# Will this change to a Trainium2 kernel pass its check?

The kernel runs 3 model parts in a row (starcoder3, gmlpb, pe) on the 8 cores of one Trainium2 chip. It is written with Tile and Bass and kept as a source tree under src/, which a build step joins into one file. The check builds it, runs it in the instruction-level simulator with the race detector on, and compares the outputs with a reference. The source before the change passes.

## The change

~~~diff
--- a/src/gmlpb/layer.py
+++ b/src/gmlpb/layer.py
@@ -21,10 +21,10 @@
 def buffers(k, b):
     m = k.mem
     return [m[f"gm_{name}"][:] for name in (f"h{b}0", f"h{b}1", f"allstats{b}", f"zr{b}0", f"zr{b}1")]
-def block(k, b, x, meet, late):
+def block(k, b, x, meet, low, high):
     m = k.mem
     rows.stats(k, b, x)
-    k.rest.fill("gm_norm")
+    k.rest.fill(f"gm_norm{b}")
     rows.turn(k, b, x)
     for half in range(2):
         meet.gather(m[f"gm_h{b}{half}"][:], m[f"gm_h_own{half}"][:], "R q b t -> S q b R t")
@@ -32,21 +32,24 @@
         down.send(k, meet, "low", range(TILES, TILES + 1))
     rows.add_bias(k, b, x)
     positions.constants(k, b)
-    k.rest.fill("gm_h")
+    if b:
+        k.rest.sums(5)
+    k.rest.fill(f"gm_h{b}")
     features.gates(k, b)
     stats, all_ = m["gm_stats"][:].rearrange("p t s -> p (t s)"), m[f"gm_allstats{b}"][:]
     meet.gather(all_.rearrange("p c t s -> p c (t s)"), stats, "R p f -> S p R f")
     if b:
-        late()
+        high.send(meet)
+    else:
+        k.rest.send(meet, range(1))
     features.values(k, b)
     pe_layer.early_loads(k, ("qkv", "o")[b], f"gm_allstats{b}")
-    if b == 0:
-        down.last_low_rows(k, 3)
-        late()
     if b:
         enter.tables(k)
         k.rest.fill("gm_stats1")
     else:
+        down.last_low_rows(k, 3)
+        low.send(meet)
         for half in range(2):
             positions.transpose(k, 1, half)
             k.rest.fill(f"gm_stats0{half}")
@@ -54,15 +57,18 @@
     features.mix(k, b)
     features.send(k, b, meet)
     k.rest.fill(f"gm_parts{b}")
+    if b == 0:
+        k.sends.hold(["gm_zr01"])
+        k.rest.send(meet, range(1, 2))
 def run(k):
     rows_ = lambda t: k.mem["sc_y0" if t < TILES else "sc_y0_last"][16 * t : 16 * t + 16, :]
-    low = Output(k, "y0_low", rows_, 512, k.outs[0][:, 0:512], range(TILES + 1))
-    outs = buffers(k, 0) + buffers(k, 1) + [k.mem[f"sc_low_recv{TILES}"][:]] + k.rest.buffers(range(2)) + [low.all[:]]
-    with meeting(k, outs, n=len(outs) - 1, phases=2, roots=1) as meet:
-        block(k, 0, lambda: k.mem["sc_y0"][0:ROWS, :], meet, lambda: low.send(meet))
+    low, high = Output(k, "y0_low", rows_, 512, k.outs[0][:, 0:512], range(TILES + 1)), k.rest.output(range(2))
+    outs = buffers(k, 0) + buffers(k, 1) + [k.mem[f"sc_low_recv{TILES}"][:]] + k.rest.buffers(range(2))
+    with meeting(k, outs + [low.all[:], high.all[:]], phases=2, roots=2) as meet:
+        block(k, 0, lambda: k.mem["sc_y0"][0:ROWS, :], meet, low, high)
         meet.phase_over()
         pe_layer.early_loads(k, "tables", "gm_zr01")
         rows.collect(k, 0, "gm_x")
-        block(k, 1, lambda: k.mem["gm_x"][:], meet, lambda: k.rest.send(meet, range(2)))
-    return low
+        block(k, 1, lambda: k.mem["gm_x"][:], meet, low, high)
+    return [low, high]
 
--- a/src/pe/attend.py
+++ b/src/pe/attend.py
@@ -33,10 +33,10 @@
         if i == 2:
             scaled.append(scale(k, 0))
         t, one = divmod(i - HEADS - 2, HEADS)
-        if extra and i >= 7:
+        if extra:
             others = [lambda mixed, work=extra.pop(0): work(banks)]
         else:
-            others = [lambda mixed: idle(k, (5, 4, 3, 3, 2)[min(i, 4)], banks)]
+            others = [lambda mixed: idle(k, 3 if i < 4 else 2, banks)]
         return ([lambda mixed: project(t, one, mixed)] if 0 <= t < TILES else []) + others
     def mixed_out(t):
         return m["pe_mix"][:, P * t : P * t + P], k.bank(OUT)[:, 0:P]
--- a/src/pe/layer.py
+++ b/src/pe/layer.py
@@ -11,8 +11,9 @@
     k.stream.hold([behind])
     k.stream.send([{"tables": loads.tables, "qkv": loads.w_qkv, "o": lambda k: loads.weights(k, "o")}[name](k)])
 def late_loads(k):
+    k.stream.hold(["pe_h1"])
     k.stream.send([loads.repeated(k, "pe_scales", ("ls_a", "ls_m")), loads.repeated(k, "pe_bias", ("b_o", "b_down"))])
-    k.stream.send([loads.weights(k, "down"), loads.weights(k, "up")])
+    k.stream.send([loads.weights(k, "up")] + loads.w_down(k))
 def send_parts(k, meet, pieces):
     for t, j in pieces:
         meet.scatter_rows((k.mem[f"pe_recv{t}{j}"][:], k.mem[f"pe_part{t}{j}"][:]))
@@ -25,7 +26,7 @@
     halves = [m[f"pe_out{j}"] for j in range(COLS)]
     y2 = LastOutput(k, halves, lambda t, cols: m[f"pe_y{cols.start // 512}"][16 * t : 16 * t + 16, :], k.outs[2], range(TILES))
     recv = [m[f"pe_recv{t}{j}"][:] for t in range(TILES) for j in range(COLS)]
-    high = [k.rest.output(range(2))] + [k.rest.output(range(t, t + 1)) for t in range(2, 5)]
+    high = [k.rest.output(range(t, t + 1)) for t in range(2, 5)]
     roots = [one.all[:] for one in (y1, *high)] + [half[:] for half in halves]
     outs = [m[f"pe_h{i}"][:] for i in range(2)] + recv + [m[f"pe_h2{i}"][:] for i in range(2)] + roots
     n = len(outs) + len(recv) + 2
@@ -39,19 +40,16 @@
         y1.send(meet)
         k.rest.fill("pe_h")
         late_loads(k)
-        k.rest.sums(5)
         for one in (*before, y1):
             one.write()
         qkv.run(k)
         table(k, ACT.Exp)
+        attend.run(k, k.rest.pieces(3))
         k.rest.send(meet, range(4, 5))
+        send_parts(k, meet, [(t, j) for t in range(TILES) for j in range(COLS)])
+        k.rest.sums(5)
+        k.sends.hold([f"pe_recv{TILES - 1}{COLS - 1}"])
         high[0].send(meet)
-        attend.run(k, k.rest.pieces(3))
-        send_parts(k, meet, [(t, j) for t in range(TILES) for j in range(COLS)])
-        k.rest.sums(2)
-        k.sends.hold([f"pe_recv{TILES - 1}{COLS - 1}"])
-        high[1].send(meet)
-        high[0].write()
         owned.base(k, 0, lambda cols: m["gm_y"][0:48, :])
         warm(k, 6, "pe_parts")
         with section(k, "pe_mid"):
@@ -67,11 +65,11 @@
         meet.phase_over()
         with section(k, "pe_scale"):
             owned.scale(k, 1)
-        for one in high[2:]:
+        for one in high[1:]:
             one.send(meet)
         owned.base(k, 1, lambda cols: m["pe_x4"][:, cols])
         warm(k, 18, "pe_h2")
-        for one in high[1:]:
+        for one in high:
             one.write()
         with section(k, "pe_mlp"):
             banks, parts = Ring([0, 1, 2, 3]), Parts(k, Ring([4, 5, 6, 7]))
--- a/src/pe/loads.py
+++ b/src/pe/loads.py
@@ -13,6 +13,10 @@
     return "pe_wqkv", [(out[:, :, P * i : P * i + P], tiles(k.ins[f"pe_w_{name}"])) for i, name in enumerate("qkv")]
 def weights(k, name):
     return f"pe_w{name}", [(k.mem[f"pe_w{name}"][:], tiles(k.ins[f"pe_w_{name}"]))]
+def w_down(k):
+    w, half = tiles(k.ins["pe_w_down"]), [k.mem[f"pe_wdown{i}"] for i in range(2)]
+    n = half[0].shape[1]
+    return [(f"pe_wdown{i}", [(half[i][:], w[:, n * i : n * i + n, :])]) for i in range(2)]
 def tables(k):
     out = k.mem["pe_rot_raw"]
     return "pe_rot_raw", [(out[:, i], k.ins["pe_" + n].rearrange("(i p) d -> p i d", p=P)) for i, n in enumerate(("cos", "sin"))]
--- a/src/pe/mlp.py
+++ b/src/pe/mlp.py
@@ -22,6 +22,6 @@
     for j in range(COLS):
         for t in range(TILES):
             cols = slice(512 * j, 512 * j + 512)
-            pairs = [(m["pe_hid"][:, b, P * t : P * t + P], m["pe_wdown"][:, b, cols]) for b in range(UP_BLOCKS)]
+            pairs = [(m["pe_hid"][:, b, P * t : P * t + P], m[f"pe_wdown{b // 2}"][:, b % 2, cols]) for b in range(UP_BLOCKS)]
             parts.group(f"pe_part{t}{j}", m[f"pe_part{t}{j}"][:], pairs, ready)
 
--- a/src/pe/owned.py
+++ b/src/pe/owned.py
@@ -14,9 +14,10 @@
             cols = slice(512 * j, 512 * j + 512)
             k.DVE.mark(k.dve.tensor_tensor(m["pe_x4"][:, cols], before(cols), m["pe_bias"][:, which, cols], OP.add))
 def scale(k, which):
-    w = k.mem[("pe_wo", "pe_wdown")[which]]
-    for b in range(w.shape[1]):
-        point = k.DVE.mark(k.dve.tensor_tensor(w[:, b, :], w[:, b, :], k.mem["pe_scales"][:, which, :], OP.mult))
+    for name in (["pe_wo"], ["pe_wdown0", "pe_wdown1"])[which]:
+        w = k.mem[name]
+        for b in range(w.shape[1]):
+            point = k.DVE.mark(k.dve.tensor_tensor(w[:, b, :], w[:, b, :], k.mem["pe_scales"][:, which, :], OP.mult))
     return point
 def collect_piece(k, j, out, banks):
     m, bank, cols = k.mem, banks.take(k.PE), slice(512 * j, 512 * j + 512)
--- a/src/pe/plan.py
+++ b/src/pe/plan.py
@@ -1,14 +1,15 @@
 from src.common.kern import BF16, F32
 from src.pe.config import COLS, HALF, KT, ROWS, TILES, TOKENS, UP_BLOCKS, WIDTH
-from src.starcoder3.plan import RA, RB, RC, RD, RE, RF, SLOT
+from src.starcoder3.plan import RA, RB, RC, RD, SLOT
 def place(k, places):
     at, s = k.mem.place, places["att"]
     at("pe_wqkv", [128, KT, 384], BF16, RC, ("gm_1", "pe_in"))
     at("pe_wo", [128, 1, WIDTH], BF16, RC + 2 * SLOT, ("gm_1", "pe_att"))
-    at("pe_wup", [128, KT, 512], BF16, RE + 8192, ("pe_in", "pe_mlp"))
-    at("pe_wdown", [128, UP_BLOCKS, WIDTH], BF16, RF, ("pe_in", "pe_mlp"))
-    at("pe_scales", [128, 2, WIDTH], BF16, RF + 8192, ("pe_att", "pe_mlp"))
-    at("pe_bias", [ROWS, 2, WIDTH], BF16, RF + 12288, ("pe_att", "pe_mlp"))
+    at("pe_wup", [128, KT, 512], BF16, RD + 27648, ("pe_in", "pe_mlp"))
+    for i in range(2):
+        at(f"pe_wdown{i}", [128, UP_BLOCKS // 2, WIDTH], BF16, RB + 2 * i * SLOT + 1024, ("pe_in", "pe_mlp"))
+    at("pe_scales", [128, 2, WIDTH], BF16, RC + 3 * SLOT + 1024, ("pe_in", "pe_mlp"))
+    at("pe_bias", [ROWS, 2, WIDTH], BF16, RC + SLOT + 1024, ("pe_in", "pe_mlp"))
     at("pe_rot_raw", [128, 2, TILES, 32], BF16, RC + 2 * SLOT + 4096, ("gm_1", "pe_in"))
     at("pe_rot_wide", [128, 2, TILES, 128], BF16, RC + 2 * SLOT + 4480, ("gm_1", "pe_in"))
     at("pe_cos", [128, TOKENS], BF16, RC + 4 * SLOT, ("gm_1", "pe_in"))
@@ -35,10 +36,10 @@
             at(f"pe_part{t}{j}", [128, 512], BF16, RA + 12800 + 2048 * t + 1024 * j, ("pe_att", "pe_mlp"))
             at(f"pe_recv{t}{j}", [128, 512], BF16, RA + 18944 + 2048 * t + 1024 * j, ("pe_in", "pe_mlp"))
     at("pe_x4", [ROWS, WIDTH], F32, RA + 25088, ("pe_mid", "pe_mlp"))
-    at("pe_n2", [ROWS, WIDTH], BF16, RD + 29696, ("pe_mid", "pe_mid"))
+    at("pe_n2", [ROWS, WIDTH], BF16, RA, ("pe_mid", "pe_mid"))
     at("pe_hid", [128, UP_BLOCKS, TOKENS], BF16, places["mix"] + 768, ("pe_mlp", "pe_mlp"))
     for j in range(COLS):
-        at(f"pe_y{j}", [ROWS, 512], BF16, RD + 31744 + 1024 * j, ("pe_mlp", "end"))
+        at(f"pe_y{j}", [ROWS, 512], BF16, RA + 2048 + 1024 * j, ("pe_mlp", "end"))
         at(f"pe_out{j}", [128, TILES, 512], BF16, RB + SLOT + 3072 * j, ("pe_in", "end"))
     assert COLS == 2
 
--- a/src/schedule.py
+++ b/src/schedule.py
@@ -16,8 +16,8 @@
     k.sends = Stream(k, "pool", k.pool, 0)
     with k.tc.manual_schedule():
         program(k)
-GAPS = {"low0": 1, "low1": 1, "gm_norm": 2, "gm_h": 3, "gm_stats00": 1, "gm_stats01": 1, "gm_stats1": 2}
-GAPS |= {"gm_parts0": 2, "gm_parts1": 2, "pe_norm": 2, "pe_h": 3}
+GAPS = {"low0": 1, "low1": 1, "gm_norm0": 2, "gm_h0": 3, "gm_stats00": 1, "gm_stats01": 1, "gm_parts0": 2}
+GAPS |= {"gm_norm1": 2, "gm_h1": 1, "gm_stats1": 2, "gm_parts1": 2, "pe_norm": 2, "pe_h": 2}
 def program(k):
     k.rest = Rest(k, GAPS)
     setup.identity(k)
@@ -25,6 +25,5 @@
     layer.queries(k)
     layer.attention(k)
     layer.mlp(k)
-    low = gm_layer.run(k)
-    pe_layer.run(k, [low])
+    pe_layer.run(k, gm_layer.run(k))
 
--- a/src/starcoder3/plan.py
+++ b/src/starcoder3/plan.py
@@ -30,7 +30,7 @@
         at(f"sc_recv{t}", [128, WIDTH], BF16, RC + SLOT * t, ("sc_att", "sc_collectA"))
         at(f"sc_low_part{t}", [128, 512], BF16, RB + SLOT * t, ("sc_upB", "gm_0"))
         at(f"sc_low_recv{t}", [128, 512], BF16, RC + SLOT * t, ("sc_upA", "gm_0"))
-        at(f"sc_high_part{t}", [128, 512 * (COLS - 1)], BF16, RB + SLOT * t + 1024, ("gm_0", "gm_1" if t < 2 else "pe_in"))
+        at(f"sc_high_part{t}", [128, 512 * (COLS - 1)], BF16, RB + SLOT * t + 1024, ("gm_0", "gm_1" if t < 3 else "pe_att"))
         at(f"sc_high_recv{t}", [128, 512 * (COLS - 1)], BF16, RD + 5120 * t, ("gm_0" if t < 2 else "pe_in", "end"))
     at("sc_affine", [128, 4, KT], F32, places["end"] + 2560, ("start", "sc_upA"))
     at("vec_rows1", [128, 128], BF16, places["end"] + 2944, ("start", "sc_upA"))
@@ -49,7 +49,7 @@
     for b in range(UP_BLOCKS):
         base, first = (RE, "sc_att") if b < 3 else (RF, "sc_upA")
         at(f"sc_wdlow{b}", [128, 512], BF16, base + SLOT * (b % 3), (first, "gm_0"))
-        at(f"sc_wdhigh{b}", [128, WIDTH - 512], BF16, base + SLOT * (b % 3) + 1024, (first, "gm_1"))
+        at(f"sc_wdhigh{b}", [128, WIDTH - 512], BF16, base + SLOT * (b % 3) + 1024, (first, "pe_att"))
 def first_norm(at):
     at("sc_x_0", [ROWS, WIDTH // 2], BF16, RC, ("start", "sc_ln1"))
     at("sc_x_1", [ROWS, WIDTH // 2], BF16, RB + 4 * SLOT, ("start", "sc_ln1"))
--- a/src/starcoder3/rest.py
+++ b/src/starcoder3/rest.py
@@ -35,9 +35,13 @@
             banks.over(k)
         self.summed = steps.stop
     def pieces(self, n):
-        steps = range(self.summed, self.summed + n)
-        self.summed = steps.stop
-        return [lambda banks, i=i: down.high_rows(self.k, (A, B)[i // PIECES], 1 + i % PIECES, banks) for i in steps]
+        groups, parts = range(self.made, self.made + n), []
+        self.made = groups.stop
+        def piece(banks, g):
+            if not parts:
+                parts.append(Parts(self.k, banks, ("act",)))
+            down.group(self.k, parts[0], g // PIECES, 1 + g % PIECES)
+        return [lambda banks, g=g: piece(banks, g) for g in groups]
     def output(self, tiles):
         k = self.k
         chunk = A if tiles.start < B.first else B
~~~

## Review

The diff rewrites pieces() in src/starcoder3/rest.py and calls k.rest.sums(5), send and output at new places in src/gmlpb/layer.py and src/pe/layer.py. This look is to find how Rest counts groups made and steps summed, what each of fill, sums, send and output reads or writes, and which tiles they name.

~~~text
$ cat -n src/starcoder3/rest.py | sed -n '1,60p'
1	from src.common.arena import BANKS
2	from src.common.order import Ring, section
3	from src.common.parts import Parts
4	from src.common.root import Output
5	from src.starcoder3 import down
6	from src.starcoder3.config import A, B, COLS, TILES
7	PIECES = COLS - 1
8	class Rest:
9	    def __init__(self, k, gaps):
10	        self.k, self.gaps, self.made, self.sent, self.summed, self.turn = k, gaps, 0, 0, 0, 0
11	    def fill(self, gap):
12	        k, groups = self.k, range(self.made, min(self.made + self.gaps[gap], PIECES * TILES))
13	        if not groups:
14	            return
15	        self.turn += 1
16	        with section(k, f"sc_rest{self.turn}"):
17	            parts = Parts(k, Ring(BANKS["rest"]), ("act",))
18	            for g in groups:
19	                down.group(k, parts, g // PIECES, 1 + g % PIECES)
20	            parts.banks.over(k)
21	        self.made = groups.stop
22	    def buffers(self, tiles):
23	        return [self.k.mem[f"sc_high_recv{t}"][:] for t in tiles]
24	    def send(self, meet, tiles):
25	        assert tiles.stop * PIECES <= self.made
26	        down.send(self.k, meet, "high", tiles)
27	        self.sent = tiles.stop
28	    def sums(self, n):
29	        k, steps = self.k, range(self.summed, self.summed + n)
30	        assert self.sent >= (A.n if steps.stop <= PIECES else TILES)
31	        with section(k, f"sc_sums{self.summed}"):
32	            banks = Ring(BANKS["rest"])
33	            for i in steps:
34	                down.high_rows(k, (A, B)[i // PIECES], 1 + i % PIECES, banks)
35	            banks.over(k)
36	        self.summed = steps.stop
37	    def pieces(self, n):
38	        steps = range(self.summed, self.summed + n)
39	        self.summed = steps.stop
40	        return [lambda banks, i=i: down.high_rows(self.k, (A, B)[i // PIECES], 1 + i % PIECES, banks) for i in steps]
41	    def output(self, tiles):
42	        k = self.k
43	        chunk = A if tiles.start < B.first else B
44	        def rows(t):
45	            first = 16 * (t - chunk.first)
46	            return k.mem[f"sc_x1{chunk.name}"][first : first + 16, 512:]
47	        out = k.outs[0][128 * tiles.start : 128 * tiles.stop, 512:]
48	        return Output(k, f"y0_high{tiles.start}", rows, 512 * PIECES, out, tiles)
~~~

src/starcoder3/rest.py lines 12-40 showed that fill makes groups through Parts and down.group, while sums calls down.high_rows behind an assertion on sent. The pieces hunk now calls down.group instead. From these calls into down, this look asks which tiles group, send and high_rows read and write, and what waits they place.

~~~text
$ cat -n src/starcoder3/down.py | sed -n '1,70p'
1	from src.common.collect import add_parts, picker, shifted
2	from src.common.kern import OP
3	from src.common.order import section
4	from src.starcoder3.config import A, B, CHUNKS, COLS, P, ROWS, TILES, UP_BLOCKS
5	def group(k, parts, t, j):
6	    m, chunk = k.mem, A if t < B.first else B
7	    at, part, cols = P * (t - chunk.first), "high" if j else "low", slice(512 * max(0, j - 1), 512 * max(1, j))
8	    pairs = [(m[f"sc_hid{chunk.name}{b}"][:, at : at + P], m[f"sc_wd{part}{b}"][:, cols]) for b in range(UP_BLOCKS)]
9	    if j == 0:
10	        parts.group(f"sc_low_part{t}", m[f"sc_low_part{t}"][:], pairs)
11	    else:
12	        parts.group(f"sc_high_part{t}", m[f"sc_high_part{t}"][:, 512 * (j - 1) : 512 * j], pairs)
13	def send(k, meet, which, tiles):
14	    pairs = [(k.mem[f"sc_{which}_recv{t}"][:], k.mem[f"sc_{which}_part{t}"][:]) for t in tiles]
15	    for some in [[pair] for pair in pairs] if which == "low" else [pairs]:
16	        meet.scatter_rows(*some)
17	def low_rows(k, bank):
18	    m, cols, rows = k.mem, slice(0, 512), 16 * (TILES - 1)
19	    received = [m[f"sc_low_recv{t}"][:] for t in range(TILES - 1)]
20	    residual = [(shifted(k, c.rows, 16 * c.first, rows), m[f"sc_x1{c.name}"][:, cols]) for c in CHUNKS]
21	    psum, summed = add_parts(k, bank, received, rows, residual)
22	    k.DVE.wait(summed)
23	    return k.DVE.mark(k.dve.tensor_copy(m["sc_y0"][:], psum))
24	def last_low_rows(k, bank):
25	    m, first = k.mem, 16 * (TILES - 1)
26	    with section(k, "sc_low_last"):
27	        psum, w = k.bank(bank)[0:ROWS, :], shifted(k, B.rows, 16 * B.first, ROWS)
28	        k.pe.matmul(psum, picker(k, TILES - 1, ROWS), m[f"sc_low_recv{TILES - 1}"][:], start=True, stop=False)
29	        k.DVE.wait(k.PE.mark(k.pe.matmul(psum, w, m["sc_x1B"][:, 0:512], start=False, stop=True)))
30	        k.DVE.mark(k.dve.tensor_copy(m["sc_y0_last"][first:ROWS, :], psum[first:ROWS, :]))
31	def high_rows(k, chunk, j, banks):
32	    m, rows, cols, bank = k.mem, chunk.rows, slice(512 * j, 512 * j + 512), banks.take(k.PE)
33	    x1 = m[f"sc_x1{chunk.name}"]
34	    received = [m[f"sc_high_recv{t}"][:, 512 * (j - 1) : 512 * j] for t in chunk.tiles]
35	    psum, summed = add_parts(k, bank, received, rows, [])
36	    k.DVE.wait(summed)
37	    point = k.DVE.mark(k.dve.tensor_tensor(x1[:, cols], psum, x1[:, cols], OP.add))
38	    banks.free(point)
39	    return point
40	assert COLS == 6
~~~

src/starcoder3/down.py lines 7-12 showed that a piece now reads sc_hidA or sc_hidB and sc_wdhigh and writes sc_high_part, whereas high_rows at lines 31-39 read sc_high_recv. The plan hunk of src/starcoder3/plan.py sets how long sc_high_part and sc_wdhigh live. This look asks where those tiles and the constants RA to RF lie, and until which section each is kept.

~~~text
$ cat -n src/starcoder3/plan.py | sed -n '1,72p'
1	from src.common.kern import BF16, F32
2	from src.starcoder3.config import A, B, CHUNKS, COLS, HEADS, KT, P, PIECE, PIECES, ROWS, TILES, TOKENS, UP_BLOCKS, WIDTH
3	SLOT = 6144
4	RA, RB, RC, RD, RE, RF, S = 0, 31232, 61952, 92672, 129536, 147968, 166400
5	def place(k, s):
6	    at = k.mem.place
7	    weights(at)
8	    first_norm(at)
9	    for i, c in enumerate(CHUNKS):
10	        at(f"sc_x1{c.name}", [c.rows, WIDTH], BF16, s + 6144 * i, ("start", "end"))
11	    s += 12288
12	    at("sc_bias_kv", [4, P], BF16, s, ("start", "sc_kv"))
13	    places = {"bias0": s, "att": s + 4096, "mix": s + 16640, "h2own": s + 20480, "end": s + 24320}
14	    attention(at, places)
15	    for g in range(PIECES):
16	        at(f"sc_h2A_own{g}", [128, PIECE, A.rows], BF16, places["bias0"] + 2048 + 384 * g, ("sc_collectA", "sc_upA"))
17	        own = (places["h2own"] + 2560, places["end"] + 3200)[g // 2] + 576 * (g % 2)
18	        at(f"sc_h2B_own{g}", [128, PIECE, B.rows], BF16, own, ("sc_collectA", "sc_upA"))
19	        at(f"sc_h2A{g}", [128, 8, PIECE, A.rows], BF16, RA + 3200 * g, ("sc_collectA", "sc_upA"))
20	        at(f"sc_h2B{g}", [128, 8, PIECE, B.rows], BF16, RA + 12800 + 4608 * g, ("sc_collectA", "sc_upB"))
21	        at(f"sc_n2A{g}", [A.rows, P * PIECE], BF16, RB + 1536 * g, ("sc_collectA", "sc_collectA"))
22	        at(f"sc_n2B{g}", [B.rows, P * PIECE], BF16, RB + SLOT + 1536 * g, ("sc_collectA", "sc_upA"))
23	    at("sc_temp2", [128, PIECE * B.rows], F32, places["att"] + 11392, ("sc_collectA", "sc_upA"))
24	    for b in range(UP_BLOCKS):
25	        at(f"sc_hidA{b}", [128, 256], BF16, places["att"] + 512 * b, ("sc_upA", "gm_1"))
26	        at(f"sc_hidB{b}", [128, 384], BF16, places["att"] + 3072 + 768 * b, ("sc_upA", "pe_in"))
27	    for t in range(TILES):
28	        part = ("sc_collectA" if t == 4 else "sc_att", "sc_att" if t < 2 else "sc_collectA")
29	        at(f"sc_part{t}", [128, WIDTH], BF16, RB + SLOT * t, part)
30	        at(f"sc_recv{t}", [128, WIDTH], BF16, RC + SLOT * t, ("sc_att", "sc_collectA"))
31	        at(f"sc_low_part{t}", [128, 512], BF16, RB + SLOT * t, ("sc_upB", "gm_0"))
32	        at(f"sc_low_recv{t}", [128, 512], BF16, RC + SLOT * t, ("sc_upA", "gm_0"))
33	        at(f"sc_high_part{t}", [128, 512 * (COLS - 1)], BF16, RB + SLOT * t + 1024, ("gm_0", "gm_1" if t < 2 else "pe_in"))
34	        at(f"sc_high_recv{t}", [128, 512 * (COLS - 1)], BF16, RD + 5120 * t, ("gm_0" if t < 2 else "pe_in", "end"))
35	    at("sc_affine", [128, 4, KT], F32, places["end"] + 2560, ("start", "sc_upA"))
36	    at("vec_rows1", [128, 128], BF16, places["end"] + 2944, ("start", "sc_upA"))
37	    at("sc_affine_raw", [4 * PIECES, P * PIECE], BF16, RC + 4 * SLOT + 1280, ("start", "sc_ln1"))
38	    at("sc_y0", [16 * (TILES - 1), 512], BF16, places["end"], ("gm_0", "end"))
39	    at("sc_y0_last", [ROWS, 512], BF16, places["mix"] + 2560, ("gm_0", "gm_1"))
40	    return places
41	def weights(at):
42	    for g in range(4):
43	        at(f"sc_wk{g}", [128, 6, 256], BF16, RB + SLOT * g, ("start", "sc_kv"))
44	        at(f"sc_wv{g}", [128, 6, 256], BF16, RB + SLOT * g + 3072, ("start", "sc_kv"))
45	        at(f"sc_wq{g}", [128, 6, 384], BF16, RE + 4608 * g, ("start", "sc_q"))
46	        at(f"sc_wup{g}", [128, 6, 768], BF16, RD + 9216 * g, ("start", "sc_upB"))
47	    for h in range(HEADS):
48	        at(f"sc_wo{h}", [128, WIDTH], BF16, RF + SLOT * h, ("start", "sc_collectA"))
49	    for b in range(UP_BLOCKS):
50	        base, first = (RE, "sc_att") if b < 3 else (RF, "sc_upA")
51	        at(f"sc_wdlow{b}", [128, 512], BF16, base + SLOT * (b % 3), (first, "gm_0"))
52	        at(f"sc_wdhigh{b}", [128, WIDTH - 512], BF16, base + SLOT * (b % 3) + 1024, (first, "gm_1"))
53	def first_norm(at):
54	    at("sc_x_0", [ROWS, WIDTH // 2], BF16, RC, ("start", "sc_ln1"))
55	    at("sc_x_1", [ROWS, WIDTH // 2], BF16, RB + 4 * SLOT, ("start", "sc_ln1"))
56	    at("sc_temp1", [128, PIECE * B.rows], F32, RC + 4 * SLOT + 3072, ("start", "sc_ln1"))
57	    at("sc_n", [ROWS, WIDTH], BF16, RC + SLOT, ("start", "sc_ln1"))
58	    own = RC + 2 * SLOT
59	    for g in range(PIECES):
60	        at(f"sc_h1A_own{g}", [128, PIECE, A.rows], BF16, own + 384 * g, ("start", "sc_kv"))
61	        at(f"sc_h1B_own{g}", [128, PIECE, B.rows], BF16, own + 1536 + 576 * g, ("start", "sc_kv"))
62	        at(f"sc_h1A{g}", [128, 8, PIECE, A.rows], BF16, RA + 3200 * g, ("start", "sc_q"))
63	        at(f"sc_h1B{g}", [128, 8, PIECE, B.rows], BF16, RA + 12800 + 4608 * g, ("start", "sc_att"))
64	    at("sc_v_own", [128, 2, ROWS], BF16, RC + 2 * SLOT + 3840, ("start", "sc_kv"))
65	    at("sc_k_dup", [128, 8, ROWS], BF16, RC + 2 * SLOT + 4352, ("start", "sc_kv"))
66	    at("sc_v_dup", [ROWS, 8, 128], BF16, RC + 3 * SLOT, ("start", "sc_kv"))
67	    at("sc_rot_raw", [128, 2, TILES, 64], BF16, RC + 3 * SLOT + 2048, ("start", "sc_ln1"))
68	    at("vec_rows0", [128, 128], BF16, RC + 3 * SLOT + 4608, ("start", "sc_q"))
69	def attention(at, places):
70	    s = places["att"]
71	    at("sc_q", [128, HEADS, TOKENS], BF16, s, ("sc_q", "sc_att"))
72	    at("sc_kT", [128, TOKENS], BF16, s + 3840, ("sc_q", "sc_att"))
~~~

src/starcoder3/plan.py lines 25-26 gave sc_hidA until gm_1 and sc_hidB from places att plus 3072 until pe_in; the hunk does not extend sc_hidB although pieces may read it in attend. Line 33 puts sc_high_part2 at RB+2*SLOT+1024, the new place of pe_wdown1. Which other pe tiles lie over these ranges, and from which section?

~~~text
$ cat -n src/pe/plan.py | sed -n '1,50p'
1	from src.common.kern import BF16, F32
2	from src.pe.config import COLS, HALF, KT, ROWS, TILES, TOKENS, UP_BLOCKS, WIDTH
3	from src.starcoder3.plan import RA, RB, RC, RD, RE, RF, SLOT
4	def place(k, places):
5	    at, s = k.mem.place, places["att"]
6	    at("pe_wqkv", [128, KT, 384], BF16, RC, ("gm_1", "pe_in"))
7	    at("pe_wo", [128, 1, WIDTH], BF16, RC + 2 * SLOT, ("gm_1", "pe_att"))
8	    at("pe_wup", [128, KT, 512], BF16, RE + 8192, ("pe_in", "pe_mlp"))
9	    at("pe_wdown", [128, UP_BLOCKS, WIDTH], BF16, RF, ("pe_in", "pe_mlp"))
10	    at("pe_scales", [128, 2, WIDTH], BF16, RF + 8192, ("pe_att", "pe_mlp"))
11	    at("pe_bias", [ROWS, 2, WIDTH], BF16, RF + 12288, ("pe_att", "pe_mlp"))
12	    at("pe_rot_raw", [128, 2, TILES, 32], BF16, RC + 2 * SLOT + 4096, ("gm_1", "pe_in"))
13	    at("pe_rot_wide", [128, 2, TILES, 128], BF16, RC + 2 * SLOT + 4480, ("gm_1", "pe_in"))
14	    at("pe_cos", [128, TOKENS], BF16, RC + 4 * SLOT, ("gm_1", "pe_in"))
15	    at("pe_sin", [128, TOKENS], BF16, RC + 4 * SLOT + 1024, ("gm_1", "pe_in"))
16	    at("pe_n", [ROWS, 512], BF16, places["h2own"], ("pe_in", "pe_in"))
17	    for i in range(2):
18	        at(f"pe_h_own{i}", [128, HALF, ROWS], BF16, places["h2own"] + 1024 + 384 * i, ("pe_in", "pe_in"))
19	        at(f"pe_h2_own{i}", [128, HALF, ROWS], BF16, places["h2own"] + 1792 + 384 * i, ("pe_mid", "pe_mid"))
20	        at(f"pe_h{i}", [128, 8, HALF, ROWS], BF16, RA + 3072 * i, ("pe_in", "pe_in"))
21	        at(f"pe_h2{i}", [128, 8, HALF, ROWS], BF16, RA + 6144 + 3072 * i, ("pe_in", "pe_mlp"))
22	    at("pe_q", [128, TOKENS], BF16, s, ("pe_in", "pe_att"))
23	    at("pe_k", [128, TOKENS], BF16, s + 768, ("pe_in", "pe_att"))
24	    at("pe_v", [128, TILES, 128], BF16, s + 1536, ("pe_in", "pe_att"))
25	    for i in range(3):
26	        at(f"pe_raw{i}", [128, TOKENS], BF16, s + 7680 + 768 * i, ("pe_in", "pe_in"))
27	        at(f"pe_p{i}", [128, TOKENS], BF16, s + 7680 + 768 * i, ("pe_att", "pe_att"))
28	        at(f"pe_pT{i}", [128, TOKENS], BF16, s + 9984 + 768 * i, ("pe_att", "pe_att"))
29	    for i in range(4):
30	        turn = s + 9984 + 768 * i if i < 3 else places["mix"] + 768
31	        at(f"pe_turn{i}", [128, TOKENS], BF16, turn, ("pe_in", "pe_in"))
32	    at("pe_mix", [128, TOKENS], BF16, places["mix"], ("pe_att", "pe_att"))
33	    for t in range(TILES):
34	        for j in range(COLS):
35	            at(f"pe_part{t}{j}", [128, 512], BF16, RA + 12800 + 2048 * t + 1024 * j, ("pe_att", "pe_mlp"))
36	            at(f"pe_recv{t}{j}", [128, 512], BF16, RA + 18944 + 2048 * t + 1024 * j, ("pe_in", "pe_mlp"))
37	    at("pe_x4", [ROWS, WIDTH], F32, RA + 25088, ("pe_mid", "pe_mlp"))
38	    at("pe_n2", [ROWS, WIDTH], BF16, RD + 29696, ("pe_mid", "pe_mid"))
39	    at("pe_hid", [128, UP_BLOCKS, TOKENS], BF16, places["mix"] + 768, ("pe_mlp", "pe_mlp"))
40	    for j in range(COLS):
41	        at(f"pe_y{j}", [ROWS, 512], BF16, RD + 31744 + 1024 * j, ("pe_mlp", "end"))
42	        at(f"pe_out{j}", [128, TILES, 512], BF16, RB + SLOT + 3072 * j, ("pe_in", "end"))
43	    assert COLS == 2
~~~

The printed lines of src/starcoder3/plan.py showed lifetimes as pairs of section names passed to place, but not what place does with them. This look, which follows from that call, asks where place is defined, where the sections such as pe_in, pe_att and gm_1 are named, and whether overlap is checked.

~~~text
$ grep -rnE 'def place|"pe_in"|"pe_att"|"gm_1"|"sc_upA"|def section|def hold|\.hold\(|late_loads|def idle|meeting\(' src
src/starcoder3/layer.py:28:    with meeting(k, outs, phases=1) as meet:
src/starcoder3/layer.py:41:    k.stream.hold([f"sc_h1B{PIECES - 1}"])
src/starcoder3/layer.py:52:    with meeting(k, outs, n=len(outs) + 1, phases=3) as meet:
src/starcoder3/layer.py:58:        k.stream.hold(["sc_recv1"])
src/starcoder3/layer.py:77:        k.stream.hold([f"sc_h2A{PIECES - 1}"])
src/starcoder3/layer.py:82:        k.stream.hold([f"sc_recv{TILES - 1}"])
src/starcoder3/layer.py:94:    k.stream.hold(["sc_h2B0"])
src/starcoder3/layer.py:115:    with meeting(k, [m[f"sc_low_recv{t}"][:] for t in range(TILES - 1)], phases=1) as meet:
src/starcoder3/plan.py:5:def place(k, s):
src/starcoder3/plan.py:16:        at(f"sc_h2A_own{g}", [128, PIECE, A.rows], BF16, places["bias0"] + 2048 + 384 * g, ("sc_collectA", "sc_upA"))
src/starcoder3/plan.py:18:        at(f"sc_h2B_own{g}", [128, PIECE, B.rows], BF16, own, ("sc_collectA", "sc_upA"))
src/starcoder3/plan.py:19:        at(f"sc_h2A{g}", [128, 8, PIECE, A.rows], BF16, RA + 3200 * g, ("sc_collectA", "sc_upA"))
src/starcoder3/plan.py:22:        at(f"sc_n2B{g}", [B.rows, P * PIECE], BF16, RB + SLOT + 1536 * g, ("sc_collectA", "sc_upA"))
src/starcoder3/plan.py:23:    at("sc_temp2", [128, PIECE * B.rows], F32, places["att"] + 11392, ("sc_collectA", "sc_upA"))
src/starcoder3/plan.py:25:        at(f"sc_hidA{b}", [128, 256], BF16, places["att"] + 512 * b, ("sc_upA", "gm_1"))
src/starcoder3/plan.py:26:        at(f"sc_hidB{b}", [128, 384], BF16, places["att"] + 3072 + 768 * b, ("sc_upA", "pe_in"))
src/starcoder3/plan.py:32:        at(f"sc_low_recv{t}", [128, 512], BF16, RC + SLOT * t, ("sc_upA", "gm_0"))
src/starcoder3/plan.py:33:        at(f"sc_high_part{t}", [128, 512 * (COLS - 1)], BF16, RB + SLOT * t + 1024, ("gm_0", "gm_1" if t < 2 else "pe_in"))
src/starcoder3/plan.py:34:        at(f"sc_high_recv{t}", [128, 512 * (COLS - 1)], BF16, RD + 5120 * t, ("gm_0" if t < 2 else "pe_in", "end"))
src/starcoder3/plan.py:35:    at("sc_affine", [128, 4, KT], F32, places["end"] + 2560, ("start", "sc_upA"))
src/starcoder3/plan.py:36:    at("vec_rows1", [128, 128], BF16, places["end"] + 2944, ("start", "sc_upA"))
src/starcoder3/plan.py:39:    at("sc_y0_last", [ROWS, 512], BF16, places["mix"] + 2560, ("gm_0", "gm_1"))
src/starcoder3/plan.py:50:        base, first = (RE, "sc_att") if b < 3 else (RF, "sc_upA")
src/starcoder3/plan.py:52:        at(f"sc_wdhigh{b}", [128, WIDTH - 512], BF16, base + SLOT * (b % 3) + 1024, (first, "gm_1"))
src/pe/layer.py:11:    k.stream.hold([behind])
src/pe/layer.py:13:def late_loads(k):
src/pe/layer.py:33:    with meeting(k, outs + k.rest.buffers(range(2, 5)), n=n, phases=2, roots=len(roots)) as meet:
src/pe/layer.py:41:        late_loads(k)
src/pe/layer.py:52:        k.sends.hold([f"pe_recv{TILES - 1}{COLS - 1}"])
src/pe/plan.py:4:def place(k, places):
src/pe/plan.py:6:    at("pe_wqkv", [128, KT, 384], BF16, RC, ("gm_1", "pe_in"))
src/pe/plan.py:7:    at("pe_wo", [128, 1, WIDTH], BF16, RC + 2 * SLOT, ("gm_1", "pe_att"))
src/pe/plan.py:8:    at("pe_wup", [128, KT, 512], BF16, RE + 8192, ("pe_in", "pe_mlp"))
src/pe/plan.py:9:    at("pe_wdown", [128, UP_BLOCKS, WIDTH], BF16, RF, ("pe_in", "pe_mlp"))
src/pe/plan.py:10:    at("pe_scales", [128, 2, WIDTH], BF16, RF + 8192, ("pe_att", "pe_mlp"))
src/pe/plan.py:11:    at("pe_bias", [ROWS, 2, WIDTH], BF16, RF + 12288, ("pe_att", "pe_mlp"))
src/pe/plan.py:12:    at("pe_rot_raw", [128, 2, TILES, 32], BF16, RC + 2 * SLOT + 4096, ("gm_1", "pe_in"))
src/pe/plan.py:13:    at("pe_rot_wide", [128, 2, TILES, 128], BF16, RC + 2 * SLOT + 4480, ("gm_1", "pe_in"))
src/pe/plan.py:14:    at("pe_cos", [128, TOKENS], BF16, RC + 4 * SLOT, ("gm_1", "pe_in"))
src/pe/plan.py:15:    at("pe_sin", [128, TOKENS], BF16, RC + 4 * SLOT + 1024, ("gm_1", "pe_in"))
(92 lines in all)
~~~

src/pe/plan.py lines 22-28 leave s+3072 to s+7680, the range of sc_hidB, unused by pe_att tiles, and src/starcoder3/plan.py ends sc_hidB at pe_in; what place does with that stays open. The diff also drops n from meeting and raises roots in src/gmlpb/layer.py. From that call into src/common, how do counts, slots, phases and roots work?

~~~text
$ cat -n src/common/exchange.py | sed -n '1,80p'
1	from contextlib import contextmanager
2	from concourse import bass, mybir
3	from concourse.libnrt import PhysicalAddress, get_dma_mask_from_physical, logical_to_physical_core_id
4	from src.common.kern import CORES, EVERYONE
5	class Meeting:
6	    def __init__(self, k, cc, n, phases, roots):
7	        self.k, self.cc, self.turn, self.sources = k, cc, 0, []
8	        self.locals, self.root_locals = list(cc.sems[n : n + phases]), list(cc.sems[n + phases : n + phases + roots])
9	        self.local = self.locals.pop(0) if phases else None
10	    def to_root(self, out, pieces):
11	        sem, local = self.cc.sems[self.turn], self.root_locals.pop(0) if self.root_locals else None
12	        self.turn += 1
13	        for arm in self.k.tc.SwitchCoreId([mybir.EngineType.Pool]):
14	            rank = arm.logical % CORES
15	            places = [logical_to_physical_core_id(arm.logical - rank + r, arm.node_id_4) for r in range(CORES)]
16	            root = PhysicalAddress.from_phys(places[0], node_id=arm.node_id_4)
17	            masks = [get_dma_mask_from_physical(place, places[0]) for place in places]
18	            moves = []
19	            for piece, rows in pieces:
20	                moves.append(([bass.Src(rows)], [bass.Dst(piece(rank), rid=root.rid, pnc=root.pnc, write_sem=sem.sem)]))
21	            self.cc.remote_dma_fused([bass.RemoteDMATransfer(dma_engine_mask=masks[rank], pieces=moves)], local_sem=local)
22	            if local:
23	                self.cc.wait_inc(local, bin(masks[rank]).count("1"), acquire_for_writing=[rows for _, rows in pieces])
24	            if rank == 0:
25	                self.cc.wait_inc(sem, sum(bin(mask).count("1") for mask in masks), acquire=[out])
26	    def exchange(self, out, mine, source=None, **pattern):
27	        self.exchanges([(out, mine, source)], **pattern)
28	    def exchanges(self, triples, **pattern):
29	        sem, total = self.cc.sems[self.turn], 0
30	        self.turn += 1
31	        for out, mine, source in triples:
32	            total += self.cc.remote_dma_broadcast_einops(out, mine, remote_sem=sem, local_sem=self.local, **pattern)
33	            self.sources.append(mine if source is None else source)
34	        self.cc.wait_inc(sem, total, acquire=[out for out, _, _ in triples])
35	    def phase_over(self):
36	        if self.local and self.sources:
37	            n = len(self.sources) * self.k.nc.gpsimd.remote_dma_broadcast_local_sem_inc
38	            self.cc.wait_inc(self.local, n, acquire_for_writing=self.sources)
39	        self.local, self.sources = self.locals.pop(0) if self.locals else None, []
40	    def gather(self, out, mine, pattern):
41	        self.exchange(out, mine, repeat=pattern)
42	    def scatter(self, out, mine, pattern, source=None):
43	        self.exchange(out, mine, source, rearrange=pattern)
44	    def gather_turned(self, all_, own):
45	        self.gather(all_.rearrange("q c b t -> q c (b t)"), own[:].rearrange("q b t -> q (b t)"), "R q f -> S q R f")
46	    def scatter_rows(self, *pairs):
47	        self.exchanges([(received, parts, None) for received, parts in pairs], rearrange="R (S p) f -> S (R p) f")
48	@contextmanager
49	def meeting(k, outs, stream=None, n=None, phases=0, roots=0):
50	    n = n or len(outs)
51	    with k.tc.collective(replica_groups=EVERYONE, shared_outs=outs, sems=n + phases + roots, stream=stream) as cc:
52	        one = Meeting(k, cc, n, phases, roots)
53	        yield one
54	        assert one.turn == n and not one.root_locals, "a semaphore of the meeting is not used"
55	        one.phase_over()
~~~

src/common/exchange.py lines 29-34 give each exchange the next semaphore and line 54 demands turn equal n; block and run in the diff are to use 15 of them, by ten gathers and sends of buffers, low, two rest sends and two roots, if features.send makes two. The diff of src/pe/layer.py shows parts only. What is the full order of sends, holds, sections and sums there?

~~~text
$ cat -n src/pe/layer.py | sed -n '1,80p'
1	from src.common.exchange import meeting
2	from src.common.kern import ACT
3	from src.common.order import Ring, section
4	from src.common.parts import Parts
5	from src.common.root import LastOutput, Output
6	from src.common.setup import idle, table, warm
7	from src.gmlpb import rows
8	from src.pe import attend, enter, loads, mlp, owned, qkv
9	from src.pe.config import COLS, TILES
10	def early_loads(k, name, behind):
11	    k.stream.hold([behind])
12	    k.stream.send([{"tables": loads.tables, "qkv": loads.w_qkv, "o": lambda k: loads.weights(k, "o")}[name](k)])
13	def late_loads(k):
14	    k.stream.send([loads.repeated(k, "pe_scales", ("ls_a", "ls_m")), loads.repeated(k, "pe_bias", ("b_o", "b_down"))])
15	    k.stream.send([loads.weights(k, "down"), loads.weights(k, "up")])
16	def send_parts(k, meet, pieces):
17	    for t, j in pieces:
18	        meet.scatter_rows((k.mem[f"pe_recv{t}{j}"][:], k.mem[f"pe_part{t}{j}"][:]))
19	def gather(k, meet, name):
20	    for half in range(2):
21	        meet.gather_turned(k.mem[f"{name}{half}"][:], k.mem[f"{name}_own{half}"])
22	def run(k, before):
23	    m = k.mem
24	    y1 = Output(k, "y1", lambda t: m["gm_y"][16 * t : 16 * t + 16, :], 512, k.outs[1][:, :], range(4))
25	    halves = [m[f"pe_out{j}"] for j in range(COLS)]
26	    y2 = LastOutput(k, halves, lambda t, cols: m[f"pe_y{cols.start // 512}"][16 * t : 16 * t + 16, :], k.outs[2], range(TILES))
27	    recv = [m[f"pe_recv{t}{j}"][:] for t in range(TILES) for j in range(COLS)]
28	    high = [k.rest.output(range(2))] + [k.rest.output(range(t, t + 1)) for t in range(2, 5)]
29	    roots = [one.all[:] for one in (y1, *high)] + [half[:] for half in halves]
30	    outs = [m[f"pe_h{i}"][:] for i in range(2)] + recv + [m[f"pe_h2{i}"][:] for i in range(2)] + roots
31	    n = len(outs) + len(recv) + 2
32	    rows.collect(k, 1, "gm_y")
33	    with meeting(k, outs + k.rest.buffers(range(2, 5)), n=n, phases=2, roots=len(roots)) as meet:
34	        k.rest.fill("pe_norm")
35	        enter.stats(k)
36	        enter.norm(k)
37	        gather(k, meet, "pe_h")
38	        k.rest.send(meet, range(2, 4))
39	        y1.send(meet)
40	        k.rest.fill("pe_h")
41	        late_loads(k)
42	        k.rest.sums(5)
43	        for one in (*before, y1):
44	            one.write()
45	        qkv.run(k)
46	        table(k, ACT.Exp)
47	        k.rest.send(meet, range(4, 5))
48	        high[0].send(meet)
49	        attend.run(k, k.rest.pieces(3))
50	        send_parts(k, meet, [(t, j) for t in range(TILES) for j in range(COLS)])
51	        k.rest.sums(2)
52	        k.sends.hold([f"pe_recv{TILES - 1}{COLS - 1}"])
53	        high[1].send(meet)
54	        high[0].write()
55	        owned.base(k, 0, lambda cols: m["gm_y"][0:48, :])
56	        warm(k, 6, "pe_parts")
57	        with section(k, "pe_mid"):
58	            sums, turns, spare = Ring([0, 1]), Ring([2, 3]), Ring([4])
59	            owned.collect_attention(k, sums)
60	            idle(k, 8, spare)
61	            owned.norm(k, turns)
62	            sums.over(k)
63	            turns.over(k)
64	            spare.over(k)
65	        table(k, ACT.Gelu_apprx_tanh)
66	        gather(k, meet, "pe_h2")
67	        meet.phase_over()
68	        with section(k, "pe_scale"):
69	            owned.scale(k, 1)
70	        for one in high[2:]:
71	            one.send(meet)
72	        owned.base(k, 1, lambda cols: m["pe_x4"][:, cols])
73	        warm(k, 18, "pe_h2")
74	        for one in high[1:]:
75	            one.write()
76	        with section(k, "pe_mlp"):
77	            banks, parts = Ring([0, 1, 2, 3]), Parts(k, Ring([4, 5, 6, 7]))
78	            ready = mlp.up(k, banks)
79	            mlp.down(k, parts, ready)
80	            banks.over(k)
~~~

The late_loads hunk inserts k.stream.hold of pe_h1 and the gm hunk inserts k.sends.hold of gm_zr01, and src/pe/layer.py line 52 holds on a pe_recv tile. What hold and send do was not shown yet. This look, from those calls, asks what hold waits on and which instructions of the two streams it delays.

~~~text
$ grep -rnE . src/common/stream.py
1:class Stream:
2:    def __init__(self, k, name, engine, depth):
3:        self.k, self.name, self.engine, self.turn = k, name, engine, 0
4:        self.held = k.tc.alloc_semaphore(f"{name}_held")
5:        self.ring = [k.tc.alloc_semaphore(f"{name}{i}") for i in range(depth)]
6:    def hold(self, names):
7:        done = {}
8:        with self.k.tc.tile_critical(name=f"{self.name}_hold{self.turn}", done=done):
9:            tensors = [self.k.mem[x][:] for x in names]
10:            self.engine.keepalive_nop([self.engine.lower_ap(x) for x in tensors])
11:            self.engine.nop().then_inc(self.held, 1)
12:            done[(self.held, 1)] = tensors
13:    def send(self, loads, **how):
14:        assert len(loads) <= len(self.ring)
15:        done = {}
16:        with self.k.tc.tile_critical(name=f"{self.name}_{self.turn}", done=done):
17:            for name, dmas, *sources in loads:
18:                sem = self.ring[self.turn % len(self.ring)]
19:                self.turn += 1
20:                for out, in_ in dmas:
21:                    self.engine.dma_start(out=out, in_=in_, **how).then_inc(sem, 16)
22:                done[(sem, 16 * len(dmas))] = [self.k.mem[x][:] for x in (name, *sources)]
~~~

src/starcoder3/rest.py line 1 imports BANKS from src.common.arena and the plans call k.mem.place with section pairs. Whether an access to sc_hidB after pe_in is checked, and whether two overlapping lifetimes are refused, was not shown. This look asks what place stores and what the sections turn into.

~~~text
$ cat -n src/common/arena.py | sed -n '1,80p'
1	import math
2	from concourse import mybir
3	from src.stages import WHEN
4	SLAB = 207 * 1024
5	BANKS = {
6	    "scores": (0, 1),
7	    "turned": (2, 3),
8	    "mixed": 4,
9	    "beside": (5, 6, 7),
10	    "first_norm": (0, 1, 2, 3),
11	    "queries": (2, 3, 4, 5, 6, 7),
12	    "turn_a": (1, 2, 3),
13	    "hidden": (0, 1, 2, 3, 4, 5),
14	    "sums_b": (6, 7),
15	    "turn_b": (0, 1, 6, 7),
16	    "low": (4, 5, 6),
17	    "rest": (6, 7),
18	}
19	class Placed:
20	    def __init__(self, name, handle, touch):
21	        self.name, self.handle, self.touch, self.shape = name, handle, touch, handle.shape
22	    def __getitem__(self, key):
23	        self.touch(self.name, self.handle)
24	        return self.handle[key]
25	class Arena:
26	    def __init__(self, nc, touch):
27	        self.nc, self.touch = nc, touch
28	        self.base = -(-nc.sbuf_base // 32) * 32
29	        nc.alloc_sbuf_tensor("arena", [128, SLAB], mybir.dt.uint8)
30	        self.placed, self.tensors = [], {}
31	    def place(self, name, shape, dtype, offset, life):
32	        size, life = math.prod(shape[1:]) * mybir.dt.size(dtype), (WHEN[life[0]], WHEN[life[1]])
33	        assert offset % 32 == 0 and offset + size <= SLAB, (name, offset, size)
34	        for other, at, length, lives in self.placed:
35	            apart = at + length <= offset or offset + size <= at or lives[1] < life[0] or life[1] < lives[0]
36	            assert apart, f"{name} {offset, size, life} meets {other} {at, length, lives}"
37	        self.placed.append((name, offset, size, life))
38	        handle = self.nc.alloc_sbuf_tensor_at(name, list(shape), dtype, offset=self.base + offset)
39	        self.tensors[name] = Placed(name, handle, self.touch)
40	    def __getitem__(self, name):
41	        return self.tensors[name]
~~~

src/common/arena.py lines 34-36 refuse tiles that overlap in bytes and lifetimes only at placement, and line 23 calls touch at each access; src/common/stream.py lines 18-19 take semaphores from a ring that the five late loads now step through. Open: does touch check life, so that sc_hidB in attend fails?

~~~text
$ grep -rnE 'touch|Stream\(|WHEN|STAGES|enter_stage|R[A-F] \+|sc_hid|done\[|def over|Arena\(' src/common
src/common/kern.py:25:        self.section_id, self.touched, self.listed, self.users = 0, None, None, {}
src/common/kern.py:26:        self.mem = Arena(nc, self.touch)
src/common/kern.py:33:    def touch(self, name, tensor):
src/common/kern.py:34:        if self.touched is not None:
src/common/kern.py:35:            self.touched[name] = tensor
src/common/kern.py:41:    def over(self, points, *names):
src/common/kern.py:50:        self.touch(i, self.banks[i])
src/common/arena.py:3:from src.stages import WHEN
src/common/arena.py:20:    def __init__(self, name, handle, touch):
src/common/arena.py:21:        self.name, self.handle, self.touch, self.shape = name, handle, touch, handle.shape
src/common/arena.py:23:        self.touch(self.name, self.handle)
src/common/arena.py:26:    def __init__(self, nc, touch):
src/common/arena.py:27:        self.nc, self.touch = nc, touch
src/common/arena.py:32:        size, life = math.prod(shape[1:]) * mybir.dt.size(dtype), (WHEN[life[0]], WHEN[life[1]])
src/common/arena.py:39:        self.tensors[name] = Placed(name, handle, self.touch)
src/common/stream.py:12:            done[(self.held, 1)] = tensors
src/common/stream.py:22:                done[(sem, 16 * len(dmas))] = [self.k.mem[x][:] for x in (name, *sources)]
src/common/order.py:28:    def over(self, k):
src/common/order.py:37:    k.touched, k.listed, k.users, done = {}, {}, {}, {}
src/common/order.py:40:        unnamed = set(k.users) - {tensor[:].tensor.name for tensor in k.touched.values()}
src/common/order.py:42:        for name, tensor in k.touched.items():
src/common/order.py:49:    k.touched = k.listed = None
src/common/attention.py:59:    def over(self, mix):
~~~

The diff of src/pe/attend.py lets extra work run from step i equal to 0 and lines 33-40 of it show only part of run. The pieces hunk of src/starcoder3/rest.py now builds Parts on the banks that run passes. This look asks which section attend opens and which banks it passes.

~~~text
$ cat -n src/pe/attend.py | sed -n '1,75p'
1	from src.common.arena import BANKS
2	from src.common.attention import Attention, Tile
3	from src.common.order import Ring
4	from src.common.parts import Parts
5	from src.common.setup import idle
6	from src.common.weave import run as run_woven
7	from src.common.weave import weave
8	from src.pe.config import COLS, DIM, HEADS, P, TILES, TOKENS
9	from src.pe.owned import scale
10	OUT = BANKS["mixed"]
11	def query_tile(k, t, head):
12	    m, dims, bank = k.mem, slice(DIM * head, DIM * head + DIM), OUT
13	    return Tile(
14	        query=lambda: m["pe_q"][dims, P * t : P * t + P],
15	        keys=lambda: m["pe_k"][dims, :],
16	        masks=[],
17	        value=lambda j: m["pe_v"][:, j, dims],
18	        n=TILES,
19	        out=lambda: k.bank(bank)[dims, 0:P],
20	        bank=bank,
21	        last=head == HEADS - 1,
22	    )
23	def run(k, extra):
24	    m = k.mem
25	    weights, turned = Ring([f"pe_p{i}" for i in range(3)]), Ring([f"pe_pT{i}" for i in range(3)])
26	    att, banks = Attention(k, Ring(BANKS["scores"]), weights, turned, Ring(BANKS["turned"])), Ring(BANKS["beside"])
27	    parts, scaled = Parts(k, banks), []
28	    def project(t, j, mixed):
29	        cols = slice(512 * j, 512 * j + 512)
30	        pairs = [(m["pe_mix"][:, P * t : P * t + P], m["pe_wo"][:, 0, cols])]
31	        parts.group(f"pe_part{t}{j}", m[f"pe_part{t}{j}"][:], pairs, [[mixed[t], scaled]])
32	    def pieces(i):
33	        if i == 2:
34	            scaled.append(scale(k, 0))
35	        t, one = divmod(i - HEADS - 2, HEADS)
36	        if extra and i >= 7:
37	            others = [lambda mixed, work=extra.pop(0): work(banks)]
38	        else:
39	            others = [lambda mixed: idle(k, (5, 4, 3, 3, 2)[min(i, 4)], banks)]
40	        return ([lambda mixed: project(t, one, mixed)] if 0 <= t < TILES else []) + others
41	    def mixed_out(t):
42	        return m["pe_mix"][:, P * t : P * t + P], k.bank(OUT)[:, 0:P]
43	    def everything():
44	        steps = [query_tile(k, t, head) for t in range(TILES) for head in range(HEADS)]
45	        mixed = yield from weave(k, att, steps, HEADS, mixed_out, pieces)
46	        for i in range(len(steps) + 2, HEADS * (TILES + 1) + 2):
47	            for piece in pieces(i):
48	                piece(mixed)
49	        yield
50	    run_woven(k, "pe_att", att, banks, HEADS * TILES + 3, everything(), "pe_mix")
51	    assert COLS == HEADS and TOKENS == P * TILES
~~~

src/pe/attend.py lines 36-39 pass the ring of BANKS beside, and the src/common grep shows touch recording names, no life check in its lines; stream depth stayed unshown and open. Heaviest: pe_wdown1 loads at line 15 over sc_high_part2, sent at line 38, released at line 67. From exchange.py lines 32-38, how does the library treat a source before acquire_for_writing?

~~~text
$ grep -rnE acquire_for_writing lib/concourse
(library or docs, not printed)
~~~

The grep of lib/concourse led to tile.py 629-644: a send given local_sem= is counted on that slot, and it is left to the kernel to announce its increment by wait_inc on the slot, within the arm that issued the send, with the send's sources in acquire_for_writing. Stream depth and the gm plan stay open. Does the check report the pe_wdown1 load over sc_high_part2 as a race?

## Verdict

1. The change places pe_wdown1 at RB+2*SLOT+1024, exactly where src/starcoder3/plan.py line 33 puts sc_high_part2. Before, pe_wdown lay at RF and sc_high_part2 lived until pe_in. The hunk shortens its life to gm_1, so the overlap assertion (arena.py 34-36) accepts the pair.
2. Yet src/pe/layer.py line 38 still sends tiles 2 and 3 in the pe meeting, and down.py line 14 makes sc_high_part2 a source. exchange.py line 34 names the received buffers in acquire=; sources are released by phase_over (exchange.py lines 35-38), called at src/pe/layer.py line 67.
3. late_loads at line 41 loads pe_wdown1 before that release. Its new hold names pe_h1, a gather issued before the send, and does not prove that the send has read its source. The wait that names the source comes later in the program, in phase_over, so this earlier writer is likely unordered against the remote read. This risk weighs most: a data race.
4. sc_hidB, s+3072 to s+7680, meets no pe_att tile in src/pe/plan.py, and the printed touch lines show no life check.
5. With two exchanges in features.send (unread), gm uses 10+1+2+2=15 semaphores, matching 15 outs, and two roots.
6. The load should not deadlock: it likely does not wait for phase_over.
7. Open: stream ring depth for five loads, gm tiles near the moved pe tiles, features.send, and Parts in attend. They weigh less than step 3.

Forecast: data race.

## The check

~~~text
tile_stack_starcoder3_gmlpb_pe.py: 50 modules, 2038 lines
E   concourse.bass_interp.WorkerRaceCondition: Worker process crashed during simulation: 2 (exit code 1), 3 (exit code 1), 4 (exit code 1), 5 (exit code 1), 6 (exit code 1), 7 (exit code 1), 8 (exit code 1)
E   Worker 2 raised bass_rust.RaceCondition: Single-core race (core 1)
E   WRITE(timed_kernel/pe_wdown1_320) without proper synchronization with prior op READ(timed_kernel/sc_high_part2_247) that updates collective_29_88 to 48, but this WRITE only waited on collective_29_88 >= 0. The prior op reads the source of core 1's remote-DMA group 52: 7 of 8 directions arrived; core 1 semaphore 126: arrival value 50, this WRITE is ordered after 48; core 7 semaphore 126: arrival value 54, this WRITE is ordered after 48; core 6 semaphore 126: arrival value 50, this WRITE is ordered after 48; core 5 semaphore 126: arrival value 50, this WRITE is ordered after 48; core 4 semaphore 126: arrival value 50, this WRITE is ordered after 48; core 3 semaphore 126: arrival value 54, this WRITE is ordered after 48; core 2 semaphore 126: arrival value 50, this WRITE is ordered after 48 (semaphore values counted in increments since the start of the program). The current op is SDMA packets on HWDGE queue of SP (qSPDynamicHW) engines 0,1,2,3,4,5,6,7,8,9,10,11,12,13,14,15 (#98 on engine 0).
E   Prior Instruction I-5685 :  PL RemoteDMABroadcastHostgenTriggerAnt wait:S[act_line]>=114 out=[dt.bfloat16@timed_kernel/sc_high_recv2_248_set:[[2560, 128], [1, 2560]]] in=[dt.bfloat16@timed_kernel/sc_high_part2_247_set:[[2560, 128], [1, 2560]]] contiguous_bytes=5120 remote_sem=126 remote_sem_name=collective_7_88 local_sem_update=SyncUpdate(sync_type='semaphore', id=148, ant_name='collective_29_88', update_mode='sem-add-imm', update_value=16, update_reg=None) src_stride_d=4194304 src_stride_i=262144 src_stride_j=0 dst_stride_s=4194304 dst_stride_i=262144 dst_stride_j=0 dim_i=16 dim_j=1 dst_shared=False cce=0 cce_dtype=0 replica_group_size=8 port_peer_only=False  layer=timed_kernel
E   Current Instruction I-6815 :  SP DMACopy wait:S[DMAHOSTGEN0_88]>=32 out=[dt.bfloat16@timed_kernel/pe_wdown1_320_set:[[2048, 128], [1024, 2], [1, 1024]]] in=[dt.bfloat16@pe_w_down_set+262144:[[1024, 128], [131072, 2], [1, 1024]]] queue=qSPDynamicHW mode=Copy oob_is_err=True cce_op=AluOpType.bypass single_packet=False ant_dge_precooked=True  update:S[sp3]+=16 layer=timed_kernel
E   Prior READ AP: PhysicalAccessPattern(ap=[[2560, 16], [1, 2560]], offset=0, dtype=dt.bfloat16, dynamic_ap_info=None, memref='timed_kernel/sc_high_part2_247', memsetref='timed_kernel/sc_high_part2_247_set', shape_register=None, bass_ap=None)
E   Current WRITE AP: PhysicalAccessPattern(ap=[[2048, 128], [1024, 2], [1, 1024]], offset=0, dtype=dt.bfloat16, dynamic_ap_info=None, memref='timed_kernel/pe_wdown1_320', memsetref='timed_kernel/pe_wdown1_320_set', shape_register=None, bass_ap=None)
E   Shadow view of prior READ:1921
E   Shadow view of current WRITE:2009
E   Prior Instruction Traceback:
E     File "test_sim_stack_starcoder3_gmlpb_pe.py", line 1161, in test_tile_stack_starcoder3_gmlpb_pe
E       _rtest()
E     File "test_sim_stack_starcoder3_gmlpb_pe.py", line 867, in test_tile_stack_starcoder3_gmlpb_pe
E       _ret = tile_stack_starcoder3_gmlpb_pe_kernel(tc, ins, outs)
E     File "src/main.py:7, in tile_stack_starcoder3_gmlpb_pe_kernel
E       schedule__run(common_kern__Kern(tc, ins, outs))
E     File "src/schedule.py:18, in schedule__run
E       schedule__program(k)
E     File "src/schedule.py:28, in schedule__program
E       pe_layer__run(k, gmlpb_layer__run(k))
E     File "src/pe/layer.py:39, in pe_layer__run
E       k.rest.send(meet, range(2, 4))
E     File "src/starcoder3/rest.py:26, in send
E       starcoder3_down__send(self.k, meet, "high", tiles)
E     File "src/starcoder3/down.py:16, in starcoder3_down__send
E       meet.scatter_rows(*some)
E     File "src/common/exchange.py:47, in scatter_rows
E       self.exchanges([(received, parts, None) for received, parts in pairs], rearrange="R (S p) f -> S (R p) f")
E     File "src/common/exchange.py:32, in exchanges
E       total += self.cc.remote_dma_broadcast_einops(out, mine, remote_sem=sem, local_sem=self.local, **pattern)
E     File "concourse/tile.py", line 989, in remote_dma_broadcast_einops
E     File "concourse/bass.py", line 830, in remote_dma_broadcast_einops
E   Current Instruction Traceback:
E     File "test_sim_stack_starcoder3_gmlpb_pe.py", line 1161, in test_tile_stack_starcoder3_gmlpb_pe
E       _rtest()
E     File "test_sim_stack_starcoder3_gmlpb_pe.py", line 867, in test_tile_stack_starcoder3_gmlpb_pe
E       _ret = tile_stack_starcoder3_gmlpb_pe_kernel(tc, ins, outs)
E     File "src/main.py:7, in tile_stack_starcoder3_gmlpb_pe_kernel
...
E     File "src/common/stream.py:21, in send
E       self.engine.dma_start(out=out, in_=in_, **how).then_inc(sem, 16)
E   caused by RuntimeError: in instruction I-6815: OpDebugInfo(OpDebugInfoData { op_name: None, tensorizer_id: None, filename: Some("tile_stack_starcoder3_gmlpb_pe.py"), lineno: Some(174), bass_funcname: Some("common_stream__Stream.send"), kernel_name: Some("test_tile_stack_starcoder3_gmlpb_pe:timed_kernel"), 
E   (The other workers' errors are in this exception's `raised`, and on stderr.)
1 failed
~~~

## Finding the cause

The verdict run did show the race: pe_wdown1's load overwrites sc_high_part2 while the send from src/pe/layer.py line 39 may still read it. A free place for pe_wdown1 would cure it without delaying the load; src/pe/plan.py suggests RC+4*SLOT+2048. Which gm tiles lie in RC, RD or RB, and until which section?

~~~text
$ grep -rnE 'R[A-F]\b|SLOT|"pe_|"end"' src/gmlpb
src/gmlpb/layer.py:13:        turn_vectors(k, 1, 5, scaled=[("pe_b_q", SCALE)])
src/gmlpb/plan.py:3:from src.starcoder3.plan import RA, RB, RC, RD, SLOT
src/gmlpb/plan.py:5:    at, end = k.mem.place, places["end"]
src/gmlpb/plan.py:8:        slot, wide, small = RC + SLOT * b + 1024, RC + SLOT * (2 + b) + 1024, RC + SLOT * 4 + 1024
src/gmlpb/plan.py:11:        at(f"gm_wouta{b}", [128, CORES, 512], BF16, RD + (10240, 27648)[b], ("gm_0", last))
src/gmlpb/plan.py:12:        at(f"gm_woutb{b}", [128, CORES // 2, 512], BF16, RD + (18432, 22528)[b], ("gm_0", last))
src/gmlpb/plan.py:16:        at(f"gm_wpos{b}", [128, TILES, 512], BF16, RB + SLOT * (3 + b) + 1024, ("sc_upA", "sc_upB"))
src/gmlpb/plan.py:17:        at(f"gm_bpos{b}", [P, 512], BF16, RB + SLOT * (3 + b) + 5120, ("sc_upA", "sc_upB"))
src/gmlpb/plan.py:21:        at(f"gm_wperm{b}", [128, TILES, 512], BF16, RB + SLOT * (0 if b == 0 else 2) + 1024, ("sc_upA", "sc_upB"))
src/gmlpb/plan.py:23:    low, high = RA, RA + 12800
src/gmlpb/plan.py:39:    at("gm_y", [ROWS, 512], BF16, high + 16384, ("gm_1", "end"))
src/gmlpb/plan.py:40:    at("turn_temp", [128, KT * ROWS], F32, high + 17408, ("gm_0", "end"))
~~~

Placement decides whether pe_wdown1 can move, and src/common/arena.py line 32 turns section names into WHEN numbers imported from src.stages. This look, from that import, asks how the sections are ordered, so that lives ending in gm_1, pe_in and pe_att can be compared.

~~~text
$ grep -rnE . src/stages.py
1:STAGES = """start sc_ln1 sc_kv sc_q sc_att sc_collectA sc_upA sc_upB gm_0 gm_1
2:pe_in pe_att pe_mid pe_mlp end""".split()
3:WHEN = {name: i for i, name in enumerate(STAGES)}
~~~

The race names pe_wdown1 and sc_high_part2, so the changed tree must be searched for each use of these names before moving anything. This look asks where pe_wdown and sc_high_part are placed, written and read in the whole of src.

~~~text
$ grep -rnE 'pe_wdown|sc_high_part|sc_\{which\}_part' src
src/starcoder3/down.py:12:        parts.group(f"sc_high_part{t}", m[f"sc_high_part{t}"][:, 512 * (j - 1) : 512 * j], pairs)
src/starcoder3/down.py:14:    pairs = [(k.mem[f"sc_{which}_recv{t}"][:], k.mem[f"sc_{which}_part{t}"][:]) for t in tiles]
src/starcoder3/plan.py:33:        at(f"sc_high_part{t}", [128, 512 * (COLS - 1)], BF16, RB + SLOT * t + 1024, ("gm_0", "gm_1" if t < 3 else "pe_att"))
src/pe/owned.py:17:    for name in (["pe_wo"], ["pe_wdown0", "pe_wdown1"])[which]:
src/pe/mlp.py:25:            pairs = [(m["pe_hid"][:, b, P * t : P * t + P], m[f"pe_wdown{b // 2}"][:, b % 2, cols]) for b in range(UP_BLOCKS)]
src/pe/plan.py:10:        at(f"pe_wdown{i}", [128, UP_BLOCKS // 2, WIDTH], BF16, RB + 2 * i * SLOT + 1024, ("pe_in", "pe_mlp"))
src/pe/loads.py:17:    w, half = tiles(k.ins["pe_w_down"]), [k.mem[f"pe_wdown{i}"] for i in range(2)]
src/pe/loads.py:19:    return [(f"pe_wdown{i}", [(half[i][:], w[:, n * i : n * i + n, :])]) for i in range(2)]
~~~

The printed stages put gm_1 before pe_in and pe_att, and src/gmlpb/plan.py line 8 derives slot, wide and small from RC with last still unread. Whether RC+4*SLOT+2048 up to RD is free from pe_in on depends on the tiles under small. What are their sizes and lives?

~~~text
$ cat -n src/gmlpb/plan.py | sed -n '1,45p'
1	from src.common.kern import BF16, F32
2	from src.gmlpb.config import CORES, KT, OWN, P, ROWS, TILES, WIDE
3	from src.starcoder3.plan import RA, RB, RC, RD, SLOT
4	def place(k, places):
5	    at, end = k.mem.place, places["end"]
6	    for b in range(2):
7	        last = f"gm_{b}"
8	        slot, wide, small = RC + SLOT * b + 1024, RC + SLOT * (2 + b) + 1024, RC + SLOT * 4 + 1024
9	        at(f"gm_wg{b}", [128, KT, OWN], BF16, slot, ("sc_upA", last))
10	        at(f"gm_wv{b}", [128, KT, WIDE], BF16, slot + 1536, ("sc_upA", last))
11	        at(f"gm_wouta{b}", [128, CORES, 512], BF16, RD + (10240, 27648)[b], ("gm_0", last))
12	        at(f"gm_woutb{b}", [128, CORES // 2, 512], BF16, RD + (18432, 22528)[b], ("gm_0", last))
13	        at(f"gm_wposT{b}", [128, TILES, 512], BF16, wide, ("sc_upA", last))
14	        at(f"gm_c{b}1", [128, 512], BF16, wide + 4096, ("sc_upA", last))
15	        at(f"gm_c{b}0", [128, 512], BF16, small + 1024 * b, ("sc_upA", last))
16	        at(f"gm_wpos{b}", [128, TILES, 512], BF16, RB + SLOT * (3 + b) + 1024, ("sc_upA", "sc_upB"))
17	        at(f"gm_bpos{b}", [P, 512], BF16, RB + SLOT * (3 + b) + 5120, ("sc_upA", "sc_upB"))
18	    for b in range(2):
19	        at(f"gm_bg{b}", [1, OWN], BF16, end + 1024 + 384 * b, ("start", "gm_1"))
20	        at(f"gm_bo{b}", [ROWS, 512], BF16, places["bias0"] + 1024 * b, ("sc_upA", "gm_1"))
21	        at(f"gm_wperm{b}", [128, TILES, 512], BF16, RB + SLOT * (0 if b == 0 else 2) + 1024, ("sc_upA", "sc_upB"))
22	        at(f"gm_bp{b}", [P, 512], BF16, small + 2048 + 1024 * b, ("sc_upA", "gm_1"))
23	    low, high = RA, RA + 12800
24	    for half in range(2):
25	        at(f"gm_h0{half}", [128, KT // 2, 8, ROWS], BF16, low + 2048 * half, ("gm_0", "gm_1"))
26	        at(f"gm_h1{half}", [128, KT // 2, 8, ROWS], BF16, high + 7680 + 2048 * half, ("gm_0", "gm_1"))
27	        at(f"gm_h_own{half}", [128, KT // 2, ROWS], BF16, high + 3072 + 256 * half, ("gm_0", "gm_1"))
28	        at(f"gm_n{half}", [128, 2, WIDE], BF16, low + 5632 + 1024 * half, ("gm_0", "gm_1"))
29	        at(f"gm_u{half}", [128, 512], BF16, low + 7680 + 1024 * half, ("gm_0", "gm_1"))
30	        at(f"gm_z{half}", [128, 512], BF16, low + 9728 + 1024 * half, ("gm_0", "gm_1"))
31	    at("gm_v", [128, TILES, OWN], BF16, low + 4096, ("gm_0", "gm_1"))
32	    at("gm_stats", [128, TILES, 6], F32, low + 11776, ("gm_0", "gm_1"))
33	    for b in range(2):
34	        at(f"gm_allstats{b}", [128, 8, TILES, 6], F32, (low + 11872, high + 3584)[b], ("gm_0", "gm_1"))
35	        at(f"gm_zr{b}0", [128, CORES, ROWS], BF16, high + 4608 + 1024 * b, ("gm_0", "gm_1"))
36	        at(f"gm_zr{b}1", [128, CORES + 1, ROWS], BF16, high + (11776, 13824)[b], ("gm_0", "gm_1"))
37	    at("gm_x", [ROWS, 512], F32, high, ("gm_0", "gm_1"))
38	    at("gm_rows_n", [ROWS, 512], BF16, high + 2048, ("gm_0", "gm_1"))
39	    at("gm_y", [ROWS, 512], BF16, high + 16384, ("gm_1", "end"))
40	    at("turn_temp", [128, KT * ROWS], F32, high + 17408, ("gm_0", "end"))
~~~

The order of late_loads, rest.send and phase_over in the changed src/pe/layer.py decides whether moving the load would instead be the patch. This look asks how the changed lines stand now.

~~~text
$ cat -n src/pe/layer.py | sed -n '8,82p'
8	from src.pe import attend, enter, loads, mlp, owned, qkv
9	from src.pe.config import COLS, TILES
10	def early_loads(k, name, behind):
11	    k.stream.hold([behind])
12	    k.stream.send([{"tables": loads.tables, "qkv": loads.w_qkv, "o": lambda k: loads.weights(k, "o")}[name](k)])
13	def late_loads(k):
14	    k.stream.hold(["pe_h1"])
15	    k.stream.send([loads.repeated(k, "pe_scales", ("ls_a", "ls_m")), loads.repeated(k, "pe_bias", ("b_o", "b_down"))])
16	    k.stream.send([loads.weights(k, "up")] + loads.w_down(k))
17	def send_parts(k, meet, pieces):
18	    for t, j in pieces:
19	        meet.scatter_rows((k.mem[f"pe_recv{t}{j}"][:], k.mem[f"pe_part{t}{j}"][:]))
20	def gather(k, meet, name):
21	    for half in range(2):
22	        meet.gather_turned(k.mem[f"{name}{half}"][:], k.mem[f"{name}_own{half}"])
23	def run(k, before):
24	    m = k.mem
25	    y1 = Output(k, "y1", lambda t: m["gm_y"][16 * t : 16 * t + 16, :], 512, k.outs[1][:, :], range(4))
26	    halves = [m[f"pe_out{j}"] for j in range(COLS)]
27	    y2 = LastOutput(k, halves, lambda t, cols: m[f"pe_y{cols.start // 512}"][16 * t : 16 * t + 16, :], k.outs[2], range(TILES))
28	    recv = [m[f"pe_recv{t}{j}"][:] for t in range(TILES) for j in range(COLS)]
29	    high = [k.rest.output(range(t, t + 1)) for t in range(2, 5)]
30	    roots = [one.all[:] for one in (y1, *high)] + [half[:] for half in halves]
31	    outs = [m[f"pe_h{i}"][:] for i in range(2)] + recv + [m[f"pe_h2{i}"][:] for i in range(2)] + roots
32	    n = len(outs) + len(recv) + 2
33	    rows.collect(k, 1, "gm_y")
34	    with meeting(k, outs + k.rest.buffers(range(2, 5)), n=n, phases=2, roots=len(roots)) as meet:
35	        k.rest.fill("pe_norm")
36	        enter.stats(k)
37	        enter.norm(k)
38	        gather(k, meet, "pe_h")
39	        k.rest.send(meet, range(2, 4))
40	        y1.send(meet)
41	        k.rest.fill("pe_h")
42	        late_loads(k)
43	        for one in (*before, y1):
44	            one.write()
45	        qkv.run(k)
46	        table(k, ACT.Exp)
47	        attend.run(k, k.rest.pieces(3))
48	        k.rest.send(meet, range(4, 5))
49	        send_parts(k, meet, [(t, j) for t in range(TILES) for j in range(COLS)])
50	        k.rest.sums(5)
51	        k.sends.hold([f"pe_recv{TILES - 1}{COLS - 1}"])
52	        high[0].send(meet)
53	        owned.base(k, 0, lambda cols: m["gm_y"][0:48, :])
54	        warm(k, 6, "pe_parts")
55	        with section(k, "pe_mid"):
56	            sums, turns, spare = Ring([0, 1]), Ring([2, 3]), Ring([4])
57	            owned.collect_attention(k, sums)
58	            idle(k, 8, spare)
59	            owned.norm(k, turns)
60	            sums.over(k)
61	            turns.over(k)
62	            spare.over(k)
63	        table(k, ACT.Gelu_apprx_tanh)
64	        gather(k, meet, "pe_h2")
65	        meet.phase_over()
66	        with section(k, "pe_scale"):
67	            owned.scale(k, 1)
68	        for one in high[1:]:
69	            one.send(meet)
70	        owned.base(k, 1, lambda cols: m["pe_x4"][:, cols])
71	        warm(k, 18, "pe_h2")
72	        for one in high:
73	            one.write()
74	        with section(k, "pe_mlp"):
75	            banks, parts = Ring([0, 1, 2, 3]), Parts(k, Ring([4, 5, 6, 7]))
76	            ready = mlp.up(k, banks)
77	            mlp.down(k, parts, ready)
78	            banks.over(k)
79	            parts.banks.over(k)
80	        send_parts(k, meet, [(t, j) for j in range(COLS) for t in range(TILES)])
81	        warm(k, 6, "end")
82	        for j in range(COLS):
~~~

src/gmlpb/plan.py lines 8, 15 and 22 put gm_c10 and gm_bp over RC+4*SLOT+2048 to RC+4*SLOT+5120 with lives ending in gm_1, and the changed src/pe/layer.py shows the load at line 42 between the send at line 39 and phase_over at line 65. Does moving pe_wdown1 there, with sc_high_part2 kept alive honestly, remove the race?

The message names WRITE of pe_wdown1 against READ of sc_high_part2 by a remote DMA, with the write waiting on the local semaphore for 0 instead of 48. Line 10 of src/pe/plan.py puts pe_wdown1 at RB+2*SLOT+1024, the address that src/starcoder3/plan.py line 33 gives sc_high_part2. The latter was declared over in gm_1, so the arena accepted the overlap, yet src/pe/layer.py line 39 sends tile 2 in pe_in. The send's sources are released by phase_over at line 65, while late_loads at line 42 starts the load earlier in the program; its hold on pe_h1 proves nothing about that send. The placement and the shortened life in the change set it off.

~~~diff
--- a/src/pe/plan.py
+++ b/src/pe/plan.py
@@ -7,7 +7,7 @@
     at("pe_wo", [128, 1, WIDTH], BF16, RC + 2 * SLOT, ("gm_1", "pe_att"))
     at("pe_wup", [128, KT, 512], BF16, RD + 27648, ("pe_in", "pe_mlp"))
     for i in range(2):
-        at(f"pe_wdown{i}", [128, UP_BLOCKS // 2, WIDTH], BF16, RB + 2 * i * SLOT + 1024, ("pe_in", "pe_mlp"))
+        at(f"pe_wdown{i}", [128, UP_BLOCKS // 2, WIDTH], BF16, (RB + 1024, RC + 4 * SLOT + 2048)[i], ("pe_in", "pe_mlp"))
     at("pe_scales", [128, 2, WIDTH], BF16, RC + 3 * SLOT + 1024, ("pe_in", "pe_mlp"))
     at("pe_bias", [ROWS, 2, WIDTH], BF16, RC + SLOT + 1024, ("pe_in", "pe_mlp"))
     at("pe_rot_raw", [128, 2, TILES, 32], BF16, RC + 2 * SLOT + 4096, ("gm_1", "pe_in"))
--- a/src/starcoder3/plan.py
+++ b/src/starcoder3/plan.py
@@ -30,7 +30,7 @@
         at(f"sc_recv{t}", [128, WIDTH], BF16, RC + SLOT * t, ("sc_att", "sc_collectA"))
         at(f"sc_low_part{t}", [128, 512], BF16, RB + SLOT * t, ("sc_upB", "gm_0"))
         at(f"sc_low_recv{t}", [128, 512], BF16, RC + SLOT * t, ("sc_upA", "gm_0"))
-        at(f"sc_high_part{t}", [128, 512 * (COLS - 1)], BF16, RB + SLOT * t + 1024, ("gm_0", "gm_1" if t < 3 else "pe_att"))
+        at(f"sc_high_part{t}", [128, 512 * (COLS - 1)], BF16, RB + SLOT * t + 1024, ("gm_0", "gm_1" if t < 2 else "pe_att"))
         at(f"sc_high_recv{t}", [128, 512 * (COLS - 1)], BF16, RD + 5120 * t, ("gm_0" if t < 2 else "pe_in", "end"))
     at("sc_affine", [128, 4, KT], F32, places["end"] + 2560, ("start", "sc_upA"))
     at("vec_rows1", [128, 128], BF16, places["end"] + 2944, ("start", "sc_upA"))
~~~

The arena should accept both placements, since the gm tiles under RC+4*SLOT+2048 end in gm_1 and pe_sin ends below that offset. The race on sc_high_part2 should vanish and the kernel likely passes; the stream ring with five late loads remains the unread risk.

~~~text
tile_stack_starcoder3_gmlpb_pe.py: 50 modules, 2038 lines
Relative error of output 0 in the simulator: 5.286e-03
Relative error of output 1 in the simulator: 7.751e-03
Relative error of output 2 in the simulator: 8.249e-03
1 passed
~~~

The fix was run again with one part left out at a time (lines of the changed kernel):
- src/pe/plan.py:10: needed; without it: E   AssertionError: pe_wdown1 (44544, 4096, (10, 13)) meets sc_high_part2 (44544, 5120, (8, 11))
- src/starcoder3/plan.py:33: not needed, the check passes without it.

What is left of the fix, which passes:

~~~diff
--- a/src/pe/plan.py
+++ b/src/pe/plan.py
@@ -7,7 +7,7 @@
     at("pe_wo", [128, 1, WIDTH], BF16, RC + 2 * SLOT, ("gm_1", "pe_att"))
     at("pe_wup", [128, KT, 512], BF16, RD + 27648, ("pe_in", "pe_mlp"))
     for i in range(2):
-        at(f"pe_wdown{i}", [128, UP_BLOCKS // 2, WIDTH], BF16, RB + 2 * i * SLOT + 1024, ("pe_in", "pe_mlp"))
+        at(f"pe_wdown{i}", [128, UP_BLOCKS // 2, WIDTH], BF16, (RB + 1024, RC + 4 * SLOT + 2048)[i], ("pe_in", "pe_mlp"))
     at("pe_scales", [128, 2, WIDTH], BF16, RC + 3 * SLOT + 1024, ("pe_in", "pe_mlp"))
     at("pe_bias", [ROWS, 2, WIDTH], BF16, RC + SLOT + 1024, ("pe_in", "pe_mlp"))
     at("pe_rot_raw", [128, 2, TILES, 32], BF16, RC + 2 * SLOT + 4096, ("gm_1", "pe_in"))
~~~

## Why

In the changed kernel, src/pe/plan.py line 10 puts pe_wdown1 at RB+2*SLOT+1024, where sc_high_part2 starts. The latter's declared life was cut to gm_1, so the arena accepted the overlap, yet src/pe/layer.py line 39 still sends it in the pe meeting. late_loads, line 42, precedes phase_over, line 65, whose wait_inc names the sent sources. RaceCondition sets the WRITE of pe_wdown1, on SP's queue, against the remote DMA's READ of sc_high_part2: the READ updates collective_29_88 to 48, the WRITE waited for 0. Moving pe_wdown1 to RC+4*SLOT+2048 alone passed; the longer life alone met the arena's assertion. No run tried a later load at RB+2*SLOT+1024.

In these runs, loading pe_wdown1 over sc_high_part2 before the phase_over after that tile's send failed; keeping pe's down weights off sc_high_part2 held.

Read before the verdict: src/starcoder3/rest.py:1-60, src/starcoder3/down.py:1-70, src/starcoder3/plan.py:1-72, src/pe/plan.py:1-50, src/common/exchange.py:1-80, src/pe/layer.py:1-80, src/common/arena.py:1-80, src/pe/attend.py:1-75.
